# Will this change to a Trainium2 kernel pass its check?

The kernel runs 3 model parts in a row (pythia1b, helium, granmoe) on the 8 cores of one Trainium2 chip. It is written with Tile and Bass and kept as a source tree under src/, which a build step joins into one file. The check builds it, runs it in the instruction-level simulator with the race detector on, and compares the outputs with a reference. The source before the change passes.

## The change

~~~diff
--- a/src/granmoe/body.py
+++ b/src/granmoe/body.py
@@ -10,21 +10,24 @@
     take(lane_1, 2)
     project.root(k, 5, squared)
     project.keep(k, 7, project.products(k, 7))
-    take(lane_1, 2)
+    take(lane_1)
+    h_body.send_lane(k, 1)
     take(sort)
     found = attend.top(k, 6, attend.scores(k, 6))
     powers = attend.powers(k, 6, found)
-    take(lane_1)
-    h_body.send_lane(k, 1)
+    warm(k, 5)
     take(lane_0, 3)
     attend.sums(k, (5, 7), powers)
     mixed = attend.mix(k, 1)
     take(lane_0)
-    warm_wide(k, 2, 0, k.a["g_wo"][:, 0, :512])
+    h_finish.turn(k, 5)
+    rows = h_finish.sum_and_turn(k, (2, 3))
+    take(rows, 1)
     k.part_z = attend.output(k, 6, mixed)
-    h_finish.turn(k, 5)
+    return rows
+def wait_for_parts(k):
     finish.residual(k, 7)
-    return h_finish.sum_and_turn(k, (2, 3))
-def wait_for_parts(k):
-    warm_wide(k, 4, 4, k.a["g_wo"][:, 0, :512])
+    warm(k, 5)
+def warm(k, count):
+    warm_wide(k, count, 0, k.a["g_wo"][:, 0, :512])
 
--- a/src/schedule.py
+++ b/src/schedule.py
@@ -138,7 +138,7 @@
     rows = g_body.decode(k, lane_1, sort)
     exchange.to_root(k, [g_finish.parts(k)])
     for n in range(2):
-        take(rows, 1)
+        take(rows, n)
         piece = row_transfer(k.a[f"rows_h{n}"][:, :OWN], k.a[f"rows_h{n}"])
         exchange.to_root(k, [exchange.Job(f"rows_h{n}", [piece], k.pieces_h[n], from_root=False)])
     g_body.wait_for_parts(k)
~~~

## Review

The change moves the lane send, the warm-up matmuls, the output product and the row turn in src/granmoe/body.py. What does the unchanged file look like in full, and which modules does it import?

~~~text
$ cat -n src/granmoe/body.py | sed -n '1,60p'
1	from src.common.kit import take
2	from src.common.warm import warm_wide
3	from src.granmoe import attend, finish, project
4	from src.helium import body as h_body
5	from src.helium import finish as h_finish
6	def decode(k, lane_1, sort):
7	    k.act.preload_act_table_set("natural_log_exp_and_others")
8	    lane_0 = h_finish.fold(k)
9	    squared = project.inputs(k, 6)
10	    take(lane_1, 2)
11	    project.root(k, 5, squared)
12	    project.keep(k, 7, project.products(k, 7))
13	    take(lane_1, 2)
14	    take(sort)
15	    found = attend.top(k, 6, attend.scores(k, 6))
16	    powers = attend.powers(k, 6, found)
17	    take(lane_1)
18	    h_body.send_lane(k, 1)
19	    take(lane_0, 3)
20	    attend.sums(k, (5, 7), powers)
21	    mixed = attend.mix(k, 1)
22	    take(lane_0)
23	    warm_wide(k, 2, 0, k.a["g_wo"][:, 0, :512])
24	    k.part_z = attend.output(k, 6, mixed)
25	    h_finish.turn(k, 5)
26	    finish.residual(k, 7)
27	    return h_finish.sum_and_turn(k, (2, 3))
28	def wait_for_parts(k):
29	    warm_wide(k, 4, 4, k.a["g_wo"][:, 0, :512])
~~~

The second part of the change alters take(rows, 1) to take(rows, n) in src/schedule.py. How does the surrounding schedule consume the rows generator?

~~~text
$ cat -n src/schedule.py | sed -n '90,165p'
90	    vectors.load_own(k)
91	    k.stream.feed(g_load.projections(k) + g_load.keys(k))
92	    prompt.projections(k, prompt.front(k))
93	    k.stream.feed(h_load.gate(k), k.k_filled)
94	    prompt.attention_and_up(k)
95	    k.hold(k.pool, k.softmax_done)
96	    project.clear(k)
97	    second.up_first_half(k, range(2))
98	    second.prepare_on_dve(k)
99	    take(second.down(k, "b", range(16)))
100	    second.send_parts(k, "b")
101	    second.turn_keys(k)
102	    second.up_first_half(k, range(2, 8))
103	    second.gather_half_b(k)
104	    up = h_load.up_low(k)
105	    k.stream.feed(up[:3], sent(k, "part_b"))
106	    k.stream.feed(up[3:], arrival(k, "y"), sent(k, "y"))
107	    k.stream.feed(h_load.up_high(k) + h_load.down(k) + g_load.output(k), k.up_done)
108	    prepare.repeat_keys(k)
109	    project.keep_residual(k)
110	    half_a = second.down(k, "a", range(16))
111	    take(half_a, 6)
112	    k.pieces_b = second.turn_rows(k, "b", k.folded_b)
113	    second.send_rows(k, "b", *k.pieces_b, arrival(k, "y"))
114	    prepare.load_library(k)
115	    for n in range(2):
116	        take(half_a, 2)
117	        h_norm.squares(k, n)
118	    take(half_a)
119	    second.send_parts(k, "a", arrival(k, "y"))
120	    h_norm.scale_input(k)
121	    h_norm.add_squares(k)
122	def layer_two(k):
123	    h_body.gate_and_up(k)
124	    exchange.signal(k, "gated", "recv_h0 recv_h1 rows_h0 rows_h1", k.gate_up_done)
125	    h_body.decoded_parts(k)
126	    exchange.gather(k, "x", k.a["send_x"], k.a["recv_x"], k.shared, arrival(k, "read"))
127	def end_of_layer_two(k):
128	    k.stream.feed(g_load.values(k))
129	    folded_a, sort = finish.fold(k, "a"), prepare.sort_values(k)
130	    take(sort, 3)
131	    take(h_body.down_lane(k, 0))
132	    h_body.send_lane(k, 0)
133	    lane_1 = h_body.down_lane(k, 1)
134	    take(lane_1, 2)
135	    second.rows_a(k, folded_a)
136	    return lane_1, sort
137	def layer_three(k, lane_1, sort):
138	    rows = g_body.decode(k, lane_1, sort)
139	    exchange.to_root(k, [g_finish.parts(k)])
140	    for n in range(2):
141	        take(rows, 1)
142	        piece = row_transfer(k.a[f"rows_h{n}"][:, :OWN], k.a[f"rows_h{n}"])
143	        exchange.to_root(k, [exchange.Job(f"rows_h{n}", [piece], k.pieces_h[n], from_root=False)])
144	    g_body.wait_for_parts(k)
~~~

The unchanged decode is a plain function that returns the sum_and_turn steps, and schedule lines 140 to 143 pull one step for each half. What does take do with n equal to 0?

~~~text
$ cat -n src/common/kit.py | sed -n '1,80p'
1	from itertools import islice
2	from concourse import mybir
3	from src.common.order import ENGINES, Bank, Count, Section, hold
4	from src.common.stream import Stream
5	ALU = mybir.AluOpType
6	ACT = mybir.ActivationFunctionType
7	class Kit:
8	    def __init__(self, tc, arena, ins, outs):
9	        self.tc, self.nc, self.a, self.ins, self.outs = tc, tc.nc, arena, ins, outs
10	        self.pe, self.act, self.dve = tc.nc.tensor, tc.nc.scalar, tc.nc.vector
11	        self.pool, self.sp = tc.nc.gpsimd, tc.nc.sync
12	        self.counts = {name: Count(self, "count_" + name) for name in ENGINES}
13	        self.banks = [Bank(b) for b in range(8)]
14	        self.section, self.seen = None, {}
15	        self.stream = Stream(self)
16	        self.small = {name: Count(self, "small_" + name, step=16) for name in ("gains", "trig", "biases", "rest")}
17	        self.loaded, self.ports = {}, {}
18	    def all_counts(self):
19	        return [*self.counts.values(), *self.stream.slots, *self.small.values()]
20	    def open(self, name, ends=("pe", "act", "dve")):
21	        return Section(self, name, ends)
22	    def hold(self, engine, *marks):
23	        hold(self, engine, marks)
24	    def done(self, engine, inst):
25	        return self.counts[engine].mark(inst)
26	    def settle(self, engine, inst):
27	        mark = self.done(engine, inst)
28	        self.hold(getattr(self, engine), mark)
29	        return mark
30	    def now(self, engine):
31	        return self.counts[engine].now()
32	    def bank(self, number):
33	        self.hold(self.pe, *self.banks[number].free)
34	        self.banks[number].free = ()
35	    def release(self, number, *marks):
36	        self.banks[number].free += marks
37	def take(steps, n=99):
38	    for _ in islice(steps, n):
39	        pass
~~~

The change moves turn and sum_and_turn, which come from src/helium/finish.py. Which engines, banks and tiles do fold, turn and sum_and_turn touch?

~~~text
$ cat -n src/helium/finish.py | sed -n '1,60p'
1	from src.common.exchange import arrival
2	from src.common.fold import sum_parts
3	from src.common.kit import ALU
4	from src.common.shapes import CORES, HALF, OWN, P
5	ROWS = 96
6	def _piece(k, n, lane):
7	    return k.a[f"rows_h{n}"][:, :OWN].rearrange("p (q j) -> p j q", j=2)[:, lane, :]
8	def fold(k):
9	    k.hold(k.dve, arrival(k, "part_h0"))
10	    yield from sum_parts(k, k.a["recv_h0"])
11	    own = k.dve.tensor_tensor(k.a["own_h"], k.a["fold_tmp"][:, 0, :HALF], k.a["own_b"][:, 0, :], ALU.add)
12	    k.folded_h = k.done("dve", own)
13	def turn(k, bank):
14	    k.bank(bank)
15	    k.hold(k.pe, k.folded_h)
16	    out = k.a.bf16(bank, ROWS, 2, P)
17	    for n in range(2):
18	        last = k.pe.transpose(out[:, n, :], k.a["own_h"][:, ROWS * n : ROWS * (n + 1)], k.a["ident"])
19	    k.hold(k.act, k.done("pe", last))
20	    k.pieces_h = [(k.done("act", k.act.copy(_piece(k, n, 0), out[:, n, :])),) for n in range(2)]
21	    k.release(bank, *k.pieces_h[1])
22	def sum_and_turn(k, banks):
23	    k.hold(k.pe, arrival(k, "part_h1"))
24	    for n, bank in enumerate(banks):
25	        k.bank(bank)
26	        out, tokens = k.a.f32(bank, ROWS, P), slice(ROWS * n, ROWS * (n + 1))
27	        k.pe.matmul(out, k.a["own_b"][:, 1, tokens], k.a["ident"], start=True, stop=False, skip_group_check=True)
28	        for r in range(CORES):
29	            last = k.pe.matmul(out, k.a["recv_h1"][:, r, tokens], k.a["ident"], start=False, stop=r == CORES - 1, skip_group_check=True)
30	        name, on, copy = (("act", k.act, k.act.copy), ("dve", k.dve, k.dve.tensor_copy))[n]
31	        k.hold(on, k.done("pe", last))
32	        kept = k.done(name, copy(_piece(k, n, 1), out))
33	        k.pieces_h[n] += (kept,)
34	        k.release(bank, kept)
35	        yield
~~~

send_lane comes from src/helium/body.py. What do down_lane and send_lane issue, and what does each lane_1 step contain?

~~~text
$ cat -n src/helium/body.py | sed -n '1,60p'
1	from src.common import exchange
2	from src.common.exchange import arrival, sent
3	from src.granmoe import prepare
4	from src.helium import down, gate_up, norm
5	from src.helium.config import HID_TILES
6	ROOT_BANK = 1
7	DOWN_BANKS = (2, 3, 4, 0)
8	def gate_and_up(k):
9	    k.joined, k.gated = [None] * HID_TILES, [None] * HID_TILES
10	    k.act.preload_act_table_set("natural_log_exp_and_others")
11	    prepare.clear_parts(k)
12	    for f in range(HID_TILES):
13	        gate_up.product(k, f, 0)
14	        if f == 1:
15	            norm.root(k, ROOT_BANK)
16	            k.act.preload_act_table_set("silu_and_others")
17	            exchange.signal(k, "read", "recv_x", k.root_summed)
18	    for f in range(HID_TILES):
19	        filled = gate_up.product(k, f, 1)
20	        gate_up.scale(k, f, filled)
21	        gate_up.join(k, f)
22	    k.gate_up_done = k.now("pe")
23	def decoded_parts(k):
24	    k.hold(k.act, sent(k, "part_a"))
25	    k.hold(k.dve, sent(k, "part_a"))
26	    down.last_tokens(k, ROOT_BANK, range(6))
27	    down.product(k, 0, DOWN_BANKS[-1], range(6))
28	    filled = down.last_tokens(k, ROOT_BANK, range(6, 7))
29	    down.keep_last(k, ROOT_BANK, filled)
30	    down.keep_part(k, 0, DOWN_BANKS[-1], down.product(k, 0, DOWN_BANKS[-1], range(6, 7)))
31	def down_lane(k, lane):
32	    for n, d in enumerate(range(2 - lane, 16, 2)):
33	        bank = DOWN_BANKS[(n + 7 * lane) % 4]
34	        down.keep_part(k, d, bank, down.product(k, d, bank, range(HID_TILES)))
35	        yield
36	def send_lane(k, lane):
37	    send = exchange.lane_of(k.a["send_h"], lane)
38	    exchange.scatter(k, f"part_h{lane}", send, k.a[f"recv_h{lane}"], k.now("act"), arrival(k, "gated"))
~~~

output comes from src/granmoe/attend.py. Which PSUM banks, engines and waits do scores, top, powers, sums, mix and output use?

~~~text
$ cat -n src/granmoe/attend.py | sed -n '1,80p'
1	from concourse import bass_isa, mybir
2	from src.common.kit import ACT, ALU
3	from src.common.shapes import P
4	from src.granmoe.config import LANES, NEW, PADDED, PAIRS, ROWS, SCORE_SCALE, SEQS
5	def rows_of(lane):
6	    return ROWS if lane < LANES - 1 else NEW + 1
7	def scores(k, bank):
8	    k.bank(bank)
9	    k.hold(k.pe, k.q_ready)
10	    out = k.a.f32(bank, P, LANES, 48)
11	    for lane in range(LANES):
12	        if lane == LANES - 1:
13	            k.hold(k.pe, k.key_ready)
14	        for pair in range(PAIRS):
15	            q = k.a["g_q"][:, pair, :, :].rearrange("p a g -> p (a g)")
16	            keys = k.a["keys_t"][:, pair, ROWS * lane : ROWS * lane + P]
17	            last = k.pe.matmul(out[:, lane, 4 * pair : 4 * pair + 4], keys, q, start=True, stop=True)
18	    return k.done("pe", last)
19	def top(k, bank, scored):
20	    out, top = k.a.f32(bank, P, LANES, 48), k.a["g_top"]
21	    k.hold(k.dve, scored)
22	    over_lanes = k.dve.tensor_reduce(top[:, 0, :], out.rearrange("p l n -> p n l"), axis=mybir.AxisListType.X, op=ALU.max)
23	    k.hold(k.pool, k.done("dve", over_lanes))
24	    return k.done("pool", k.pool.partition_all_reduce(top[:, 1, :], top[:, 0, :], P, bass_isa.ReduceOp.max))
25	def powers(k, bank, found):
26	    out, diff = k.a.f32(bank, P, LANES, 48), k.a["g_diff"]
27	    k.hold(k.dve, found)
28	    every = k.a["g_top"][:, 1, :].unsqueeze(1).broadcast_to([P, LANES, 48])
29	    subtracted = k.done("dve", k.dve.tensor_tensor(diff, out, every, ALU.subtract))
30	    k.release(bank, subtracted)
31	    k.hold(k.act, subtracted)
32	    return k.done("act", k.act.activation(k.a["g_p"], diff, ACT.Exp, scale=SCORE_SCALE))
33	def sums(k, banks, powers):
34	    for bank in banks:
35	        k.bank(bank)
36	    k.hold(k.pe, powers)
37	    p, total, new = k.a["g_p"], k.a.f32(banks[0], P, 48), k.a.f32(banks[1], P, 48)
38	    for lane in range(LANES):
39	        rows = rows_of(lane)
40	        last = k.pe.matmul(total, k.a["ones"][:rows, :], p[:rows, lane, :], start=lane == 0, stop=lane == LANES - 1)
41	    summed = k.done("pe", last)
42	    weighed = k.done("pe", k.pe.matmul(new, k.a["pick_new"], p[: NEW + 1, LANES - 1, :], start=True, stop=True))
43	    tmp = k.a["g_tmp"]
44	    k.hold(k.dve, summed)
45	    k.settle("dve", k.dve.reciprocal(tmp[:, 0, :], total))
46	    k.dve.tensor_tensor(tmp[:, 0, :], tmp[:, 0, :], k.a["parity"].rearrange("p r a g -> p (r a g)"), ALU.mult)
47	    k.hold(k.dve, weighed)
48	    v = k.a["g_v"].unsqueeze(2).broadcast_to([P, SEQS, 2])
49	    both = k.dve.tensor_tensor(tmp[:, 1, :].rearrange("p (t g) -> p t g", g=2), new.rearrange("p (t g) -> p t g", g=2), v, ALU.mult)
50	    ready = k.done("dve", both)
51	    for bank in banks:
52	        k.release(bank, ready)
53	def mix(k, bank):
54	    k.bank(bank)
55	    k.hold(k.pe, *k.values_made)
56	    out, p = k.a.f32(bank, P, 48), k.a["g_p"]
57	    for pair in range(PAIRS):
58	        for lane in range(LANES):
59	            v, weights = k.a["v_past"][:, lane, P * pair : P * (pair + 1)], p[:ROWS, lane, 4 * pair : 4 * pair + 4]
60	            last = k.pe.matmul(out[:, 4 * pair : 4 * pair + 4], v, weights, start=lane == 0, stop=lane == LANES - 1)
61	    tmp = k.a["g_tmp"]
62	    k.hold(k.dve, k.done("pe", last), k.now("dve"))
63	    added = k.settle("dve", k.dve.tensor_tensor(tmp[:, 2, :], tmp[:, 1, :], out, ALU.add))
64	    k.release(bank, added)
65	    mixed = k.a["g_mix"][:, :PAIRS].rearrange("p r a g -> p (r a g)")
66	    return k.done("dve", k.dve.tensor_tensor(mixed, tmp[:, 2, :], tmp[:, 0, :], ALU.mult))
67	def output(k, bank, mixed):
68	    k.bank(bank)
69	    k.hold(k.pe, mixed)
70	    out = k.a.f32(bank, P, 256)
71	    for i in range(4):
72	        for g in range(2):
73	            weights = k.a["g_mix"][:, :, :, g].rearrange("p r a -> p (r a)")
74	            rows, w = out[PADDED * i : PADDED * (i + 1), :], k.a["g_wo"][:, g, 256 * i : 256 * i + 256]
75	            last = k.pe.matmul(rows, weights, w, start=g == 0, stop=g == 1)
76	    k.hold(k.act, k.done("pe", last))
77	    kept = k.done("act", k.act.copy(k.a["recv_z"][:, 0, :], out))
78	    k.release(bank, kept)
79	    return kept
~~~

residual and parts come from src/granmoe/finish.py. Which bank and operands does residual use, and what does the z job wait on?

~~~text
$ cat -n src/granmoe/finish.py | sed -n '1,60p'
1	from src.common.exchange import Job, arrival
2	from src.common.fold import add_parts
3	from src.common.kit import ALU
4	from src.common.shapes import P
5	from src.granmoe.config import PADDED, RESIDUAL, SEQS
6	def residual(k, bank):
7	    k.bank(bank)
8	    out = k.a.bf16(bank, P, 2, 128)
9	    for i in range(4):
10	        for j in range(2):
11	            last = k.pe.transpose(out[PADDED * i : PADDED * (i + 1), j, :], k.a["g_x"][:, 2 * i + j, :], k.a["ident"])
12	    k.hold(k.dve, k.done("pe", last))
13	    k.residual_kept = k.done("dve", k.dve.tensor_copy(k.a["g_rows"].rearrange("p (q j) -> p j q", j=2), out))
14	    k.release(bank, k.residual_kept)
15	def parts(k):
16	    transfers = []
17	    for first in (0, 2 * PADDED):
18	        rows = slice(first, first + PADDED + SEQS)
19	        transfers.append((lambda rank, rows=rows: k.a["recv_z"][rows, rank, :], k.a["recv_z"][rows, 0, :]))
20	    return Job("z", transfers, (k.part_z,), from_root=False)
21	def rows(k, bank):
22	    k.bank(bank)
23	    k.hold(k.pe, arrival(k, "z"))
24	    out = k.a.f32(bank, P, 256)
25	    k.hold(k.dve, add_parts(k, out, k.a["recv_z"], opens=True))
26	    k.done("dve", k.dve.scalar_tensor_tensor(k.a["g_out"], out, RESIDUAL, k.a["g_rows"], ALU.mult, ALU.add))
~~~

warm_wide comes from src/common/warm.py. Does the warm-up allocate a PSUM tile in the given bank, and how is that tile released?

~~~text
$ cat -n src/common/warm.py | sed -n '1,40p'
1	from src.common.shapes import P
2	def warm(k, count, bank=0):
3	    k.bank(bank)
4	    for _ in range(count):
5	        k.pe.matmul(k.a.f32(bank, P, P), k.a["ones"], k.a["ones"], start=True, stop=True)
6	def warm_wide(k, count, bank, moving):
7	    k.bank(bank)
8	    for _ in range(count):
9	        k.pe.matmul(k.a.f32(bank, P, 512), k.a["ident"], moving, start=True, stop=True)
~~~

Only the later part of src/schedule.py was printed. What does its start issue before and after layer three?

~~~text
$ cat -n src/schedule.py | sed -n '1,80p'
1	from src.common import consts, exchange, store, vectors
2	from src.common.exchange import arrival, row_transfer, sent
3	from src.common.kit import take
4	from src.common.shapes import OWN
5	from src.granmoe import body as g_body
6	from src.granmoe import finish as g_finish
7	from src.granmoe import load as g_load
8	from src.granmoe import prepare
9	from src.granmoe import project
10	from src.helium import body as h_body
11	from src.helium import load as h_load
12	from src.helium import norm as h_norm
13	from src.pythia1b import finish, load, norm, prompt, second
14	def run(k):
15	    with k.open("constants", ends=("pool",)) as section:
16	        consts.emit(k)
17	        section.finish("ones", k.ones_made)
18	        norm.constants(k)
19	        prepare.constants(k)
20	    with k.open("first") as section:
21	        layer_one(k)
22	        finish_first(k, section)
23	    with k.open("middle") as section:
24	        forget_first(k)
25	        layer_two(k)
26	        finish_middle(k, section)
27	    with k.open("second") as section:
28	        forget_middle(k)
29	        layer_three(k, *end_of_layer_two(k))
30	        section.finish("rows_a", k.pieces_a[-1])
31	        section.finish("rows_h0", *k.pieces_h[0])
32	        section.finish("rows_h1", *k.pieces_h[1])
33	        section.finish("recv_z", k.part_z)
34	        section.finish("g_rows", k.residual_kept)
35	    stored(k, "rows_b", store.prompt_b)
36	    stored(k, "rows_a", store.prompt_a)
37	    stored(k, "rows_h0", store.helium_0)
38	    stored(k, "rows_h1", store.helium_1)
39	    with k.open("final"):
40	        g_finish.rows(k, 0)
41	        exchange.all_sent(k)
42	    store.decoded(k)
43	def finish_first(k, section):
44	    section.finish("recv_y", k.scaled)
45	    section.finish_loads("w_gate")
46	    finish_banks(k, section, *range(8))
47	    section.finish("h_sq0", k.square_sums)
48	    section.finish("x w_v w_q w_k h_a h_m w_up", k.up_done)
49	    section.finish("w_o w_down hid_a hid_b mix_t", k.down_done)
50	    section.finish("send_p", k.parts_kept)
51	    section.finish("recv_p fold_tmp own_b", k.folded_b)
52	    section.finish("x_own x_a x_b", k.residual_turned)
53	    section.finish("piece rows_b", k.pieces_b[-1])
54	    section.finish("k_past", k.keys_read)
55	    section.finish("keys_t", k.keys_repeated)
56	    section.finish("f_q f_k f_v", k.weights_folded)
57	    section.finish("y_last", k.kept)
58	    section.finish("g_x g_mix", k.cleared)
59	    section.finish("rows_2", k.small["biases"].now())
60	    section.finish_others(k.up_done)
61	    section.finish_loads("h_up_lo h_up_hi h_down g_wo")
62	def finish_middle(k, section):
63	    section.finish("h_hid h_root h_tmp0 h_tmp1", k.joined[-1])
64	    section.finish("h_down recv_x", k.now("pe"))
65	    finish_banks(k, section, 2, 3, 4, 0)
66	    section.finish("w_gate h_up_lo h_up_hi recv_y", k.gate_up_done)
67	    section.finish("h_sq0", k.root_summed)
68	    section.finish("send_x", k.shared)
69	    section.finish("send_h", k.now("dve"), k.now("act"))
70	    section.finish("recv_z", k.parts_cleared)
71	    section.finish_others(k.gate_up_done)
72	def finish_banks(k, section, *numbers):
73	    for n in numbers:
74	        section.finish(f"bank{n}", *k.banks[n].free)
75	def forget_first(k):
76	    k.residual_turned = k.square_sums = k.cleared = k.keys_repeated = None
77	def forget_middle(k):
78	    k.joined, k.parts_cleared = [None] * len(k.joined), None
79	def stored(k, rows, out, *after):
80	    with k.open(rows) as section:
~~~

The printed lines show that take(rows, 0) pulls nothing from islice, that send_lane passes k.now("act") and the gated arrival, and that warm_wide never releases its bank. Line 34 of src/helium/body.py calls down.keep_part, whose file was not printed yet. Which engine copies each lane 1 part into send_h?

~~~text
$ cat -n src/helium/down.py | sed -n '1,60p'
1	from src.common.shapes import HALF, P
2	from src.helium.config import HID_TILES, tile_rows
3	FIRST = 168
4	SHARED = 8
5	def _tokens(d):
6	    return slice(0, FIRST if d < SHARED else HALF)
7	def _weights(k, d, f):
8	    i, j = divmod(d, 2)
9	    return k.a["h_down"][: tile_rows(f), f, :].rearrange("p (i q j) -> p i j q", i=8, j=2)[:, i, j, :]
10	def product(k, d, bank, hidden):
11	    if hidden[0] == 0:
12	        k.bank(bank)
13	    tokens = _tokens(d)
14	    out = k.a.f32(bank, P, HALF)[:, tokens]
15	    for f in hidden:
16	        k.hold(k.pe, k.loaded[f"h_down{f}"], k.joined[f])
17	        last = k.pe.matmul(out, _weights(k, d, f), k.a["h_hid"][: tile_rows(f), f, tokens], start=f == 0, stop=f == HID_TILES - 1)
18	    return k.done("pe", last)
19	def last_tokens(k, bank, hidden):
20	    if hidden[0] == 0:
21	        k.bank(bank)
22	    out = _last(k, bank)
23	    for d in range(SHARED):
24	        for f in hidden:
25	            k.hold(k.pe, k.loaded[f"h_down{f}"], k.joined[f])
26	            moving = k.a["h_hid"][: tile_rows(f), f, FIRST:]
27	            last = k.pe.matmul(out[:, d, :], _weights(k, d, f), moving, start=d == f == 0, stop=f == HID_TILES - 1, skip_group_check=True)
28	    return k.done("pe", last)
29	def _last(k, bank):
30	    return k.a.f32(bank, P, SHARED, HALF - FIRST)
31	def keep_last(k, bank, filled):
32	    k.hold(k.act, filled)
33	    k.shared = k.done("act", k.act.copy(k.a["send_x"].rearrange("p (d t) -> p d t", d=SHARED), _last(k, bank)))
34	    k.hold(k.dve, k.shared)
35	    k.release(bank, k.done("dve", k.dve.tensor_copy(k.a["send_h"][:, :SHARED, FIRST:], _last(k, bank))))
36	def keep_part(k, d, bank, filled):
37	    tokens = _tokens(d)
38	    k.hold(k.act, filled)
39	    k.release(bank, k.done("act", k.act.copy(k.a["send_h"][:, d, tokens], k.a.f32(bank, P, HALF)[:, tokens])))
~~~

Line 3 of src/common/kit.py imports Count, Section and hold from src/common/order.py. How are marks kept, which earlier work does a mark cover, and what does a section close wait for?

~~~text
$ cat -n src/common/order.py | sed -n '1,80p'
1	from typing import NamedTuple
2	ENGINES = ("pe", "act", "dve", "pool", "sp")
3	class Mark(NamedTuple):
4	    sem: object
5	    value: int
6	    section: str | None
7	class Count:
8	    def __init__(self, k, name, step=1):
9	        self.k, self.sem, self.step, self.value = k, k.tc.alloc_semaphore(name), step, 0
10	    def mark(self, inst):
11	        inst.then_inc(self.sem, self.step)
12	        self.value += self.step
13	        return self.now()
14	    def now(self):
15	        return Mark(self.sem, self.value, self.k.section.name)
16	class Bank:
17	    def __init__(self, number):
18	        self.number, self.free = number, ()
19	class Past(dict):
20	    def __missing__(self, name):
21	        return None
22	class Section:
23	    def __init__(self, k, name, ends):
24	        self.k, self.name, self.ends, self.finished = k, name, ends, {}
25	    def finish(self, names, *marks):
26	        for name in names.split():
27	            self.finished[name] = marks
28	    def finish_others(self, mark):
29	        rest = [name for name in self.k.a.touched if name not in self.finished and not name.startswith("bank")]
30	        self.finish(" ".join(rest), mark)
31	    def finish_loads(self, names):
32	        for name in names.split():
33	            self.finished[name] = self.k.stream.marks(name)
34	    def __enter__(self):
35	        k = self.k
36	        assert k.section is None
37	        k.section, k.seen = self, {}
38	        for count in k.all_counts():
39	            count.value = 0
40	        for bank in k.banks:
41	            bank.free = ()
42	        k.a.touched.clear()
43	        k.loaded = Past()
44	        self.done = {}
45	        k.tc.no_sync_barrier()
46	        self.critical = k.tc.tile_critical(name=self.name, done=self.done)
47	        self.critical.__enter__()
48	        return self
49	    def __exit__(self, kind, value, trace):
50	        k = self.k
51	        if kind is None:
52	            self.list_done()
53	        k.section = None
54	        stop = self.critical.__exit__(kind, value, trace)
55	        if kind is None:
56	            k.tc.no_sync_barrier()
57	        return stop
58	    def list_done(self):
59	        k = self.k
60	        ends = [k.counts[name].now() for name in self.ends if k.counts[name].value]
61	        lists = {(m.sem, m.value): [] for marks in self.finished.values() for m in marks}
62	        free = {f"bank{b.number}": b.free for b in k.banks}
63	        for name in sorted(k.a.touched):
64	            marks = self.finished.get(name) or free.get(name) or ends
65	            for mark in marks:
66	                assert mark.section == self.name, f"{name}: finished at a mark of section {mark.section}"
67	                lists.setdefault((mark.sem, mark.value), []).append(k.a.whole(name))
68	        for c in k.all_counts():
69	            if c.value:
70	                lists.setdefault((c.sem, c.value), [])
71	        self.done.update(lists)
72	def hold(k, engine, marks):
73	    for mark in marks:
74	        if mark is None:
75	            continue
76	        assert mark.section in (None, k.section.name), f"a mark of section {mark.section} is waited for in {k.section.name}"
77	        key = (id(engine), id(mark.sem))
78	        if k.seen.get(key, 0) < mark.value:
79	            engine.wait_ge(mark.sem, mark.value)
80	            k.seen[key] = mark.value
~~~

In section second, the order lines fall back to the last pe, act and dve marks for a bank with an empty free list, and bank 0 now ends that way after unmarked matmuls. Lines 10 and 25 of the two finish files call sum_parts and add_parts. What do they issue, and on which engines?

~~~text
$ cat -n src/common/fold.py | sed -n '1,60p'
1	from src.common.kit import ALU
2	from src.common.shapes import CORES, P
3	def add_parts(k, out, recv, opens=False):
4	    for r in range(CORES):
5	        last = k.pe.matmul(out, k.a["ident"], recv[:, r, :], start=opens and r == 0, stop=r == CORES - 1, skip_group_check=True)
6	    return k.done("pe", last)
7	def sum_parts(k, recv):
8	    width = recv.shape[-1]
9	    tmp = k.a["fold_tmp"][:, :, :width]
10	    pairs = recv.rearrange("p (q r) t -> p q r t", r=2)
11	    k.hold(k.dve, k.now("dve"))
12	    yield k.settle("dve", k.dve.tensor_tensor(tmp, pairs[:, 0], pairs[:, 1], ALU.add))
13	    for q in range(2, CORES // 2):
14	        yield k.settle("dve", k.dve.tensor_tensor(tmp, tmp, pairs[:, q], ALU.add))
15	    yield k.settle("dve", k.dve.tensor_tensor(tmp[:, 0, :], tmp[:, 0, :], tmp[:, 1, :], ALU.add))
16	def to_rows(k, own, pieces, bank, engines, *ready):
17	    n, one = pieces[0][0].stop - pieces[0][0].start, len(set(engines)) == 1
18	    banks = [bank if one else bank + m for m in range(len(pieces))]
19	    for b in set(banks):
20	        k.bank(b)
21	    k.hold(k.pe, *ready)
22	    outs = [k.a.bf16(bank, n, len(pieces), 2, P)[:, m] if one else k.a.bf16(banks[m], n, 2, P) for m in range(len(pieces))]
23	    turned, marks = [], []
24	    for (tokens, _), out in zip(pieces, outs):
25	        for j in range(2):
26	            last = k.pe.transpose(out[:, j, :], own[:, j, tokens], k.a["ident"])
27	        turned.append(k.done("pe", last))
28	    for m, (_, piece) in enumerate(pieces):
29	        on, copy = (k.dve, k.dve.tensor_copy) if engines[m] == "dve" else (k.act, k.act.copy)
30	        k.hold(on, turned[-1 if one else m])
31	        marks.append(k.done(engines[m], copy(piece.rearrange("p (q j) -> p j q", j=2), outs[m])))
32	    for b in set(banks):
33	        k.release(b, marks[-1] if one else marks[banks.index(b)])
34	    return marks
~~~

keep_part copies with ACT alone, which k.now("act") covers. In bank 0 the last warm matmuls carry no mark, and the next user printed is the PE in g_finish.rows. Does the changed kernel pass?

## Verdict

1. The change sends lane 1 before the remaining sort steps and the all-reduce, turns half 0 before attend.output, moves residual behind the root transfers, and puts the closing warm-up in bank 0 instead of bank 4.
2. Lane send: keep_part copies on ACT (down.py 38-39); take(lane_1) exhausts the generator before k.now("act"), so every copy is covered. recv_h1 was released by the gated signal, as recv_h0 was.
3. Waits: the PE now waits for part_h1 before output. The scatter's waits, k.now("act") and gated, do not need output; part_z precedes the z job. No cycle results.
4. Generator: decode takes half 0, take(rows, 0) takes nothing, and take(rows, 1) takes half 1. Each pieces_h entry has both marks before its Job.
5. Banks: turn waits for ready on bank 5, output for subtracted on bank 6, residual for ready on bank 7, and sum_and_turn for ACT marks on banks 2 and 3 (k.bank).
6. Memory: g_wo is listed by finish_loads in section first.
7. Heaviest risk: the last five warm matmuls in bank 0 follow the last PE mark. g_finish.rows writes bank 0 on the same PE in order, and DVE waits for its later mark. Race-detector treatment of this pair was not read; likely harmless, since back-to-back warm matmuls already rely on PE order.

Forecast: passes.

## The check

~~~text
tile_stack_pythia1b_helium_granmoe.py: 42 modules, 1696 lines
Relative error of output 0 in the simulator: 4.123e-03
Relative error of output 1 in the simulator: 4.884e-03
Relative error of output 2 in the simulator: 4.925e-03
1 passed
~~~

## What the pass rests on

The check passed, so the order of the earlier lane 1 send held. src/helium/body.py line 38 passes k.now("act") to the scatter, and down.py line 39 fills send_h on ACT. Does the check fail when the scatter of lane 1 loses that one wait, while the scatter of lane 0 keeps it?

The scatter of lane 1 on the pool engine reads send_h, which keep_part fills by ACT copies (down.py line 39). The send stands right behind the last copy, as it did before the change. The mark k.now("act") makes the pool wait for these copies. Without it, the gated arrival orders nothing on this core's ACT, so the transfer can read send_h while ACT still writes it. The race detector should likely report a data race between the ACT copy and the remote DMA.

~~~diff
--- a/src/helium/body.py
+++ b/src/helium/body.py
@@ -35,5 +35,5 @@
         yield
 def send_lane(k, lane):
     send = exchange.lane_of(k.a["send_h"], lane)
-    exchange.scatter(k, f"part_h{lane}", send, k.a[f"recv_h{lane}"], k.now("act"), arrival(k, "gated"))
+    exchange.scatter(k, f"part_h{lane}", send, k.a[f"recv_h{lane}"], k.now("act") if lane == 0 else None, arrival(k, "gated"))
 
~~~

The build likely passes and the simulator stops with a RaceCondition on send_h, between an ACT copy of a lane 1 part and the pool engine's remote broadcast of part_h1.

~~~text
tile_stack_pythia1b_helium_granmoe.py: 42 modules, 1696 lines
E   concourse.bass_interp.WorkerFailure: Worker process crashed during simulation: 2 (exit code 1), 3 (exit code 1), 4 (exit code 1), 6 (exit code 1), 8 (exit code 1)
E   Worker 2 raised RuntimeError: Attempt to read data for sbuf tensor timed_kernel/send_h_3246 (id: 88) accessed memory that's potentially conflicting with
E     - timed_kernel/send_p_1111 (debug: Some(OpDebugInfo(OpDebugInfoData { op_name: None, tensorizer_id: None, filename: Some("tile_stack_pythia1b_helium_granmoe.py"), lineno: Some(43), bass_funcname: Some("common_arena__Arena.whole"), kernel_name: Some("test_tile_stack_pythia1b_helium_granmoe:timed_kernel"), 
E    [len(self.mem_ids) = 105]
E   caused by RuntimeError: in instruction I-4486: OpDebugInfo(OpDebugInfoData { op_name: None, tensorizer_id: None, filename: Some("tile_stack_pythia1b_helium_granmoe.py"), lineno: Some(240), bass_funcname: Some("common_exchange___send"), kernel_name: Some("test_tile_stack_pythia1b_helium_granmoe:timed_kernel"), 
E   (The other workers' errors are in this exception's `raised`, and on stderr.)
1 failed
~~~

## Why

In src/helium/down.py, keep_part copies the lane 1 parts into send_h on ACT, and send_lane in src/helium/body.py hands k.now("act") to the scatter of part_h1. The changed decode exhausts lane_1 before send_lane(k, 1), so that mark still covers every lane 1 copy. The changed kernel passed, and with the mark removed for lane 1 alone the run failed. These runs do not isolate the earlier turn, the later residual or the warm-up in bank 0.

The forecast of the try slipped at the kind of failure: it named a RaceCondition, but the printed error of worker 2 was a read of send_h that met bytes last written through send_p.

In these runs, the lane 1 scatter held with its ACT mark taken after the last lane 1 copy, and failed without that mark.

Read before the verdict: src/granmoe/body.py:1-60, src/schedule.py:90-165, src/common/kit.py:1-80, src/helium/finish.py:1-60, src/helium/body.py:1-60, src/granmoe/attend.py:1-80, src/granmoe/finish.py:1-60, src/common/warm.py:1-40, src/schedule.py:1-80, src/helium/down.py:1-60, src/common/order.py:1-80, src/common/fold.py:1-60.
